# Will this change to a Trainium2 kernel pass its check?

The kernel runs 3 model parts in a row (pythia1b, helium, granmoe) on the 8 cores of one Trainium2 chip. It is written with Tile and Bass and kept as a source tree under src/, which a build step joins into one file. The check builds it, runs it in the instruction-level simulator with the race detector on, and compares the outputs with a reference. The source before the change passes.

## The change

~~~diff
--- a/src/schedule.py
+++ b/src/schedule.py
@@ -68,15 +68,17 @@
         up.tiles(k, s, LATE, (6, 7))
         s.frees(k.mark["scores"], p.q, p.k)
     with Section(k) as s:
-        k.stream.run(s, granmoe_load.cache(k, "v"))
         tables.residual(k, s)
         rotation.spread(k, s)
     rotation.emit(k)
     with Section(k) as s:
         down.tiles(k, s, LATE, EVEN)
     k.x.scatter_parts(p.recv[LATE][0][:], p.part[LATE][0][:])
+    values = granmoe_load.cache(k, "v")
     with Section(k) as s:
-        down.tiles(k, s, LATE, ODD)
+        wait(k.nc.sync, down.tiles(k, s, LATE, ODD[:4]))
+        k.stream.run(s, values[:2])
+        down.tiles(k, s, LATE, ODD[4:])
     k.x.scatter_parts(p.recv[LATE][1][:], p.part[LATE][1][:])
 def late_exchange(k):
     p = k.py
@@ -84,7 +86,10 @@
         up.tiles(k, s, EARLY, (0,))
         wait(k.nc.vector, k.mark["hid", EARLY, 0])
         fold.tile_on_dve(k, s, LATE, 0)
-        up.tiles(k, s, EARLY, (1, 2, 3))
+        up.tiles(k, s, EARLY, (1, 2))
+        wait(k.nc.sync, (k.pe, k.pe.n))
+        k.stream.run(s, granmoe_load.cache(k, "v")[2:])
+        up.tiles(k, s, EARLY, (3,))
         fold.tile_on_dve(k, s, LATE, 1)
         up.tiles(k, s, EARLY, (4,))
     for j in range(2):
@@ -93,9 +98,10 @@
     nc, p = k.nc, k.py
     with Section(k) as s:
         last = [(f, *up.product(k, s, EARLY, f)) for f in (5, 6, 7)]
-        for one in last:
+        for one in last[:2]:
             up.finish(k, s, EARLY, *one)
         gains = helium_norm.gains(k, s, 0)
+        up.finish(k, s, EARLY, *last[2])
         odd_weights(k, s, gains[0], last[-1][-1])
         gains += helium_norm.gains(k, s, 1)
         nc.scalar.preload_act_table(ACT.Sqrt)
@@ -109,7 +115,9 @@
         gate.finish(k, s, made, roots[0])
     rows.send(k, p.late_rows, p.rows[LATE])
     with Section(k) as s:
-        down.tiles(k, s, EARLY, EVEN[:4])
+        down.tiles(k, s, EARLY, EVEN)
+    k.x.scatter_parts(p.recv[EARLY][0][:], p.part[EARLY][0][:])
+    with Section(k) as s:
         helium_down.tiles(k, s, range(8))
     k.x.scatter_parts(k.he.recv[0][:], k.he.part[0][:])
     with Section(k) as s:
@@ -120,31 +128,29 @@
     marks = k.stream.run(s, helium_load.gate_up(k, 1))
     for half in range(2):
         k.mark["weights", 8 + 4 * half] = marks[2 * half:2 * half + 2]
+    for engine in (k.nc.sync, k.nc.gpsimd):
+        wait(engine, up_done)
     k.stream.run(s, helium_load.down(k) + granmoe_load.output(k))
-    wait(k.nc.gpsimd, up_done)
     wait(k.nc.sync, keys.pad(k, s))
     k.stream.run(s, granmoe_load.cache(k, "k") + granmoe_load.projections(k))
 def granmoe(k):
     p, he = k.py, k.he
     with Section(k) as s:
-        down.tiles(k, s, EARLY, EVEN[4:5])
+        down.tiles(k, s, EARLY, ODD[:1])
         helium_fold.tile(k, s, 0)
     k.x.send(k.gr.y1[:], he.own[0][:, LAST], repeat="R p t -> S p R t")
     k.x.scatter_parts(he.recv[1][:], he.part[1][:])
     with Section(k) as s:
         k.nc.scalar.preload_act_table(ACT.Sqrt)
-        down.tiles(k, s, EARLY, EVEN[5:])
-        down.tiles(k, s, EARLY, ODD[:2])
+        down.tiles(k, s, EARLY, ODD[1:5])
         h, squared = granmoe_norm.rows(k, s)
         root = granmoe_norm.root(k, s, squared)
         there = granmoe_project.emit(k, s, h, root)
-    k.x.scatter_parts(p.recv[EARLY][0][:], p.part[EARLY][0][:])
     with Section(k) as s:
-        down.tiles(k, s, EARLY, ODD[2:3])
+        down.tiles(k, s, EARLY, ODD[5:6])
         new, _ = granmoe_project.turn(k, s, there)
-        down.tiles(k, s, EARLY, ODD[3:4])
+        down.tiles(k, s, EARLY, ODD[6:])
         folded = helium_fold.tile_on_dve(k, s, 1)
-        down.tiles(k, s, EARLY, ODD[4:])
         helium_fold.arrived(k, s)
     k.x.scatter_parts(p.recv[EARLY][1][:], p.part[EARLY][1][:])
     with Section(k) as s:
~~~

## Review

The diff moves the cache v loads, the pythia down tiles of the EARLY part and the scatter of EARLY part 0 in src/schedule.py. In which order do sections, stream runs and waits stand before the change?

~~~text
$ cat -n src/schedule.py | sed -n '1,80p'
1	from src.common import rows, setup, warm
2	from src.common.exchange import Exchange
3	from src.common.kernel import Kernel
4	from src.common.names import ACT, ENG
5	from src.common.order import Section, wait
6	from src.granmoe import keys, load as granmoe_load, mix as granmoe_mix, norm as granmoe_norm, output, project as granmoe_project
7	from src.granmoe import rotation, scores as granmoe_scores
8	from src.granmoe.plan import Plan as GranmoePlan
9	from src.helium import down as helium_down, fold as helium_fold, gate, load as helium_load, norm as helium_norm
10	from src.helium.config import LAST
11	from src.helium.plan import Plan as HeliumPlan
12	from src.pythia1b import down, fold, load, mix, norm, project, scores, tables, up
13	from src.pythia1b.config import EARLY, LATE
14	from src.pythia1b.plan import Plan as PythiaPlan
15	EVEN, ODD = range(0, 16, 2), range(1, 16, 2)
16	def run(tc, ins, outs):
17	    k = Kernel(tc, ins, outs)
18	    setup.place(k)
19	    k.py, k.he, k.gr = PythiaPlan(k), HeliumPlan(k), GranmoePlan(k)
20	    targets = [*k.py.recv[LATE], *k.py.recv[EARLY], *k.py.y, k.gr.y1, *k.he.recv, k.gr.recv, k.he.rows, *k.py.rows[EARLY]]
21	    with tc.manual_schedule():
22	        setup.early(k)
23	        first_loads(k)
24	        k.x = Exchange(k, [t[:] for t in targets] + [k.py.late_rows[:, :, :, :]], 17)
25	        first_rows(k)
26	        attention_and_late_rows(k)
27	        late_exchange(k)
28	        helium(k)
29	        granmoe(k)
30	        ends(k)
31	        k.x.close()
32	    k.arena.close()
33	def first_loads(k):
34	    with Section(k) as s:
35	        load.rows(k, s)
36	        k.nc.scalar.preload_act_table(ACT.Sqrt)
37	        k.stream.batch(s, k.small[5], load.angles(k) + granmoe_load.angles(k), k.nc.scalar)
38	        k.stream.batch(s, k.small[0], k.vectors[0].loads(), k.nc.sync)
39	        k.stream.batch(s, k.small[1], k.vectors[1].loads(), k.nc.sync)
40	        wait(k.nc.gpsimd, k.mark["x", 2])
41	        s.frees(k.pool.up(k.nc.gpsimd.memset(k.py.seen[:], 0.0)), k.py.seen)
42	def first_rows(k):
43	    load.own_columns(k)
44	    with Section(k) as s:
45	        for name, marks in zip(("w_k", "w_q", "w_v"), (k.stream.run(s, w) for w in load.projections(k))):
46	            for i, mark in enumerate(marks):
47	                k.mark[name, i] = mark
48	        k.stream.run(s, load.weights(k))
49	        vectors, more = norm.emit(k, s)
50	        project.emit(k, s, vectors, more)
51	def attention_and_late_rows(k):
52	    p = k.py
53	    with Section(k) as s:
54	        k.stream.run(s, helium_load.gate_up(k, 0))
55	        rest = scores.emit(k, s)
56	        up.tiles(k, s, LATE, (0,))
57	        project.turn_values(k, s)
58	        for one in rest:
59	            scores.divide(k, s, *one)
60	        up.tiles(k, s, LATE, (1, 2))
61	        mix.turn(k, s, LATE)
62	        up.tiles(k, s, LATE, (3,))
63	        mix.values(k, s, LATE)
64	        up.tiles(k, s, LATE, (4,))
65	        mix.turn(k, s, EARLY)
66	        up.tiles(k, s, LATE, (5,))
67	        mix.values(k, s, EARLY)
68	        up.tiles(k, s, LATE, (6, 7))
69	        s.frees(k.mark["scores"], p.q, p.k)
70	    with Section(k) as s:
71	        k.stream.run(s, granmoe_load.cache(k, "v"))
72	        tables.residual(k, s)
73	        rotation.spread(k, s)
74	    rotation.emit(k)
75	    with Section(k) as s:
76	        down.tiles(k, s, LATE, EVEN)
77	    k.x.scatter_parts(p.recv[LATE][0][:], p.part[LATE][0][:])
78	    with Section(k) as s:
79	        down.tiles(k, s, LATE, ODD)
80	    k.x.scatter_parts(p.recv[LATE][1][:], p.part[LATE][1][:])
~~~

The first 80 lines gave the order: cache v was loaded at line 71, right after the section whose line 69 frees p.q and p.k, and before both LATE down sections. Lines 81 to 160 of the file are next. Where do up_done, odd_weights and the EARLY scatters stand?

~~~text
$ cat -n src/schedule.py | sed -n '81,160p'
81	def late_exchange(k):
82	    p = k.py
83	    with Section(k) as s:
84	        up.tiles(k, s, EARLY, (0,))
85	        wait(k.nc.vector, k.mark["hid", EARLY, 0])
86	        fold.tile_on_dve(k, s, LATE, 0)
87	        up.tiles(k, s, EARLY, (1, 2, 3))
88	        fold.tile_on_dve(k, s, LATE, 1)
89	        up.tiles(k, s, EARLY, (4,))
90	    for j in range(2):
91	        k.x.gather_tiles(p.y[j][:], p.own[LATE][j][:])
92	def helium(k):
93	    nc, p = k.nc, k.py
94	    with Section(k) as s:
95	        last = [(f, *up.product(k, s, EARLY, f)) for f in (5, 6, 7)]
96	        for one in last:
97	            up.finish(k, s, EARLY, *one)
98	        gains = helium_norm.gains(k, s, 0)
99	        odd_weights(k, s, gains[0], last[-1][-1])
100	        gains += helium_norm.gains(k, s, 1)
101	        nc.scalar.preload_act_table(ACT.Sqrt)
102	        wait(nc.scalar, last[-1][-1])
103	        total = helium_norm.squares(k, s)
104	        roots = []
105	        made = gate.products(k, s, gains, {
106	            6: lambda _: rows.turn(k, s, p.own[LATE], (0, 1), p.rows[LATE], p.rows[LATE][:, :, 0]),
107	            10: lambda _: roots.append(helium_norm.root(k, s, total)),
108	        })
109	        gate.finish(k, s, made, roots[0])
110	    rows.send(k, p.late_rows, p.rows[LATE])
111	    with Section(k) as s:
112	        down.tiles(k, s, EARLY, EVEN[:4])
113	        helium_down.tiles(k, s, range(8))
114	    k.x.scatter_parts(k.he.recv[0][:], k.he.part[0][:])
115	    with Section(k) as s:
116	        helium_down.tiles(k, s, range(8, 16))
117	        output.zeros(k, s)
118	def odd_weights(k, s, here, up_done):
119	    wait(k.nc.sync, here)
120	    marks = k.stream.run(s, helium_load.gate_up(k, 1))
121	    for half in range(2):
122	        k.mark["weights", 8 + 4 * half] = marks[2 * half:2 * half + 2]
123	    k.stream.run(s, helium_load.down(k) + granmoe_load.output(k))
124	    wait(k.nc.gpsimd, up_done)
125	    wait(k.nc.sync, keys.pad(k, s))
126	    k.stream.run(s, granmoe_load.cache(k, "k") + granmoe_load.projections(k))
127	def granmoe(k):
128	    p, he = k.py, k.he
129	    with Section(k) as s:
130	        down.tiles(k, s, EARLY, EVEN[4:5])
131	        helium_fold.tile(k, s, 0)
132	    k.x.send(k.gr.y1[:], he.own[0][:, LAST], repeat="R p t -> S p R t")
133	    k.x.scatter_parts(he.recv[1][:], he.part[1][:])
134	    with Section(k) as s:
135	        k.nc.scalar.preload_act_table(ACT.Sqrt)
136	        down.tiles(k, s, EARLY, EVEN[5:])
137	        down.tiles(k, s, EARLY, ODD[:2])
138	        h, squared = granmoe_norm.rows(k, s)
139	        root = granmoe_norm.root(k, s, squared)
140	        there = granmoe_project.emit(k, s, h, root)
141	    k.x.scatter_parts(p.recv[EARLY][0][:], p.part[EARLY][0][:])
142	    with Section(k) as s:
143	        down.tiles(k, s, EARLY, ODD[2:3])
144	        new, _ = granmoe_project.turn(k, s, there)
145	        down.tiles(k, s, EARLY, ODD[3:4])
146	        folded = helium_fold.tile_on_dve(k, s, 1)
147	        down.tiles(k, s, EARLY, ODD[4:])
148	        helium_fold.arrived(k, s)
149	    k.x.scatter_parts(p.recv[EARLY][1][:], p.part[EARLY][1][:])
150	    with Section(k) as s:
151	        rows.turn(k, s, he.own, (0, 1), he.rows, he.rows[:, :, :, 0], folded)
152	        folded = fold.tile(k, s, EARLY, 0)
153	    rows.send_tiles(k, he.rows)
154	    with Section(k) as s:
155	        turned = keys.pairs(k, s, range(12))
156	        wait(k.nc.sync, turned[5])
157	        rows.turn(k, s, p.own[EARLY], (0,), p.rows[EARLY][0], p.rows[EARLY][0][:, :, 0], folded)
158	        there = granmoe_scores.emit(k, s, turned)
159	        folded = fold.tile(k, s, EARLY, 1)
160	        there = granmoe_mix.turn(k, s, there)
~~~

The first 80 lines name GranmoePlan, HeliumPlan and PythiaPlan through imports at lines 8, 11 and 14. The pythia plan places the tiles of the down product. Which memory do part, recv and the weights of p share, and which tiles lie over p.q and p.k?

~~~text
$ cat -n src/pythia1b/plan.py | sed -n '1,80p'
1	from src.common.names import BF, F32, P
2	from src.pythia1b.config import FF_TILES, HALF, K, Q, ROWS
3	class Plan:
4	    def __init__(self, k):
5	        a = k.arena.place
6	        self.w_k = a("early", 0, "w_k", [P, K, 256], BF, (0, 2))
7	        self.w_q = a("early", 8192, "w_q", [P, K, 256], BF, (0, 2))
8	        self.w_v = a("early", 16384, "w_v", [P, K, 256], BF, (0, 2))
9	        self.x = [a("early", 24576 + 4096 * i, f"x{i}", [P, 2048], BF, (0, 1)) for i in range(3)]
10	        self.xt = a("early", 36864, "xt", [P, K, ROWS], BF, (1, 2))
11	        self.ha = a("early", 49152, "ha", [P, K, ROWS + 2], BF, (1, 2))
12	        self.hm = a("hm", 0, "hm", [P, K, ROWS + 2], BF, (1, 6))
13	        self.w_o = a("mlp", 0, "w_o", [P, 2, 2048], BF, (0, 10))
14	        self.w_up = [a("mlp", 8192 * (1 + i), f"w_up{i}", [P, 4, 1024], BF, (0, 6)) for i in range(4)]
15	        self.w_down = [a("mlp", 8192 * (5 + i), f"w_down{i}", [P, 2, 2048], BF, (0, 10)) for i in range(4)]
16	        self.stats = a("att", 14208, "stats", [P, 2, 4, 6], F32, (1, 2))
17	        self.sums = a("att", 14400, "sums", [P, 2], F32, (1, 2))
18	        self.junk = a("att", 5376, "junk", [P, 2048], BF, (1, 1))
19	        self.mv = a("att", 14496, "mv", [P, 2, 3], F32, (1, 2))
20	        self.var = a("att", 14528, "var", [P, 2, 2], F32, (1, 2))
21	        self.split = a("att", 14560, "split", [P, 2, 2, 3], BF, (1, 2))
22	        self.mean = a("part", 6144, "mean_bc", [P, ROWS], F32, (2, 8))
23	        self.root = a("part", 7680, "root_bc", [P, ROWS], F32, (2, 8))
24	        self.tmp = [a("part", 9216 + 1536 * i, f"tmp{i}", [P, ROWS], F32, (2, 2)) for i in range(2)]
25	        self.pre = [a("part", 9216 + 768 * i, f"pre{i}", [P, HALF], F32, (3, 8)) for i in range(4)]
26	        self.folded = a("const", 1632, "folded", [P, 14, 2], F32, (2, 6))
27	        self.up_bias = a("const", 1760, "up_bias", [P, FF_TILES, 2], F32, (2, 6))
28	        self.soft = a("const", 1536, "soft", [Q, 4, 4], F32, (3, 4))
29	        self.bias = a("const", 1600, "bias_od", [P, 2], F32, (0, 11))
30	        self.xc = a("att", 2304, "xc", [P, 3, 256], BF, (1, 6))
31	        self.angle_rows = a("att", 1536, "angle_rows", [Q, 2, P], BF, (0, 1))
32	        self.angles = a("part", 2048, "angles", [Q, 4, 4, 32], BF, (0, 2))
33	        self.xct = a("att", 0, "xct", [P, 2, ROWS], BF, (0, 11))
34	        self.cos = a("att", 3840, "cos", [64, ROWS], BF, (0, 2))
35	        self.sin = a("att", 4608, "sin", [64, ROWS], BF, (0, 2))
36	        self.k = a("att", 5376, "k", [P, 2, ROWS], BF, (2, 4))
37	        self.q = a("att", 6912, "q", [P, 2, ROWS], BF, (2, 4))
38	        self.v = a("att", 8448, "v", [P, 3, 256], BF, (2, 4))
39	        self.vt = a("part", 0, "vt", [P, 2, ROWS], BF, (2, 4))
40	        self.turn = a("att", 9984, "turn", [64, 2, ROWS], F32, (2, 2))
41	        self.p = [a("att", 9984 + 768 * i, f"p{i}", [Q, ROWS], BF, (3, 4)) for i in range(4)]
42	        self.pt = [a("att", 3840, "pt_early", [P, 2, HALF], BF, (4, 4)), a("att", 13056, "pt_late", [P, 3, HALF], BF, (4, 4))]
43	        self.mix = [a("att", 1536, "mix_early", [P, 2, HALF], BF, (4, 10)), a("att", 4608, "mix_late", [P, 2, HALF], BF, (4, 5))]
44	        self.hid = [[a("hid", 3072 * (1 - h) + 384 * f, f"hid{h}{f}", [P, HALF], BF, (4, 5) if h else (6, 10)) for f in range(FF_TILES)] for h in range(2)]
45	        self.part = [[a("part", 3072 * j, f"part{h}{j}", [P, 8, HALF], BF, (5, 6) if h else (9, 11)) for j in range(2)] for h in range(2)]
46	        self.recv = [None, [a("late", 3072 * j, f"recv1{j}", [P, 8, HALF], BF, (0, 6)) for j in range(2)]]
47	        self.recv[0] = [a(*at, f"recv0{j}", [P, 8, HALF], BF, life) for j, (at, life) in enumerate(((("att", 2304), (7, 11)), (("mlp", 24576), (10, 11))))]
48	        self.y = [a("late", 6144 + 3072 * j, f"y{j}", [P, 8, HALF], BF, (0, 10)) for j in range(2)]
49	        self.own = [[a("small", 6144 + 768 * (1 - h) + 384 * j, f"own{h}{j}", [P, HALF], BF, (5, 11)) for j in range(2)] for h in range(2)]
50	        self.seen = a("const", 1824, "seen", [1, 16], BF, (0, 1))
51	        self.acc = [a("early", 29824, "acc0", [P, 4, HALF], F32, (10, 10)), a("early", 56320, "acc1", [P, 4, HALF], F32, (6, 6))]
52	        self.rows = [[a("mlp", 16384 + 4096 * j, f"rows0{j}", [Q, 2, 8, P], BF, (10, 11)) for j in range(2)], a("small", 8448, "rows1", [Q, 2, 1, 256], BF, (6, 11))]
53	        self.late_rows = k.nc.dram_tensor("late_rows", [Q, 2, 8, 256], BF)
~~~

Lines 36-37 put k and q at att 5376 and 6912 with phases 2 to 4; line 45 puts EARLY's part tiles at part 0 and 3072 for phases 9 to 11, and line 47 puts recv00 at att 2304 from phase 7. Which helium tiles share the areas part, att, mlp or early with these?

~~~text
$ cat -n src/helium/plan.py | sed -n '1,50p'
1	from src.common.names import BF, F32, P
2	from src.helium.config import FF, ROWS, UNITS
3	class Plan:
4	    def __init__(self, k):
5	        a = k.arena.place
6	        self.w_gate = [a("early", 28160 * j, f"w_gate{j}", [P, 8, UNITS], BF, (3, 8)) for j in range(2)]
7	        self.w_up = [a("early", 28160 * j + 14080, f"h_w_up{j}", [P, 8, UNITS], BF, (3, 8)) for j in range(2)]
8	        self.w_down = [a("mlp", 8192 * (1 + i), f"h_w_down{i}", [P, 2, 2048], BF, (8, 9)) for i in range(3)]
9	        self.w_down.append(a("mlp", 32768, "h_w_down3", [P, 1, 2048], BF, (8, 9)))
10	        self.g = [a("early", 56320 + 768 * i, f"g{i}", [P, ROWS], F32, (8, 8)) for i in range(2)]
11	        self.u = [a("early", 57856 + 768 * i, f"u{i}", [P, ROWS], F32, (8, 8)) for i in range(2)]
12	        self.root = a("early", 59392, "root", [P, ROWS], F32, (8, 8))
13	        self.sq = [a("hm", 9216 + 1536 * i, f"sq{i}", [P, 4, ROWS], BF, (8, 8)) for i in range(2)]
14	        self.acc = [a("small", at, f"h_acc{i}", [P, 2, ROWS], F32, (8, 8)) for i, at in enumerate((9472, 1408))]
15	        self.sums = a("small", 11008, "h_sums", [P, ROWS], BF, (8, 8))
16	        self.seen = a("small", 9472, "h_seen", [1, 16], BF, (10, 10))
17	        self.h = [a("part", 3072 * j, f"h{j}", [P, 8, ROWS], BF, (8, 8)) for j in range(2)]
18	        self.hid = [a("hid", 384 * f, f"h_hid{f}", [P, ROWS], BF, (8, 9)) for f in range(len(FF))]
19	        self.part = [a("part", 6144 + 3072 * j, f"h_part{j}", [P, 8, ROWS], BF, (9, 10)) for j in range(2)]
20	        self.recv = [a("late", 3072 * j, f"h_recv{j}", [P, 8, ROWS], BF, (9, 11)) for j in range(2)]
21	        self.own = [a("small", 7680 + 384 * j, f"h_own{j}", [P, ROWS], BF, (10, 11)) for j in range(2)]
22	        self.rows = a("mlp", 8192, "h_rows", [96, 2, 2, 8, P], BF, (10, 11))
~~~

The first read printed the import of GranmoePlan at line 8 of src/schedule.py, and the diff moves cache v. The earlier results gave the pythia and helium places. Where do cache v, cache k, the granmoe projections and output weights lie, and in which phases?

~~~text
$ cat -n src/granmoe/plan.py | sed -n '1,70p'
1	from src.common.names import BF, F32, P
2	from src.granmoe.config import K, KEYS, PAIRS, ROWS
3	class Plan:
4	    def __init__(self, k):
5	        a = k.arena.place
6	        self.w_q = a("tail", 0, "g_w_q", [P, K, P], BF, (0, 10))
7	        self.w_kv = a("tail", 2048, "g_w_kv", [P, K, P], BF, (0, 10))
8	        self.rot = a("tail", 4096, "g_rot", [P, 3, P], BF, (0, 10))
9	        self.sel = a("small", 384, "g_sel", [P, 2, P], BF, (0, 6))
10	        self.swp = a("small", 896, "g_swp", [P, 2, P], BF, (0, 6))
11	        self.angles = a("tail", 4864, "g_angles", [P, 64], BF, (5, 6))
12	        self.angle_row = a("tail", 4992, "g_angle_row", [1, 64], BF, (0, 6))
13	        self.w_o = a("mlp", 36864, "g_w_o", [P, 1024], BF, (8, 10))
14	        self.keys = [a("hm", 3072 * j, f"g_keys{j}", [P, 24, 64], BF, (8, 9)) for j in range(3)]
15	        self.v = [a("att", 5376 + 3072 * j, f"g_v{j}", [P, 24, 64], BF, (5, 10)) for j in range(3)]
16	        self.kt = a("early", 0, "g_kt", [P, PAIRS, KEYS], BF, (9, 10))
17	        self.y1 = a("small", 0, "g_y1", [P, K, ROWS], BF, (0, 11))
18	        self.sq = a("early", 14720, "g_sq", [P, K, ROWS], BF, (10, 10))
19	        self.h = a("early", 15104, "g_h", [P, K, ROWS], BF, (10, 10))
20	        self.root = a("early", 15488, "g_root", [P, ROWS], F32, (10, 10))
21	        self.qkv = a("early", 15584, "g_qkv", [P, 2, ROWS], BF, (10, 10))
22	        self.qb = a("early", 15680, "g_qb", [P, PAIRS * 52], BF, (10, 10))
23	        self.vn = a("early", 16928, "g_vn", [ROWS, 64], BF, (10, 10))
24	        self.p = a("early", 17056, "g_p", [48, KEYS], BF, (10, 10))
25	        self.pt = a("early", 17728, "g_pt", [P, 3, 48], BF, (10, 10))
26	        self.mix = a("early", 18016, "g_mix", [P, ROWS], BF, (10, 10))
27	        self.y2 = a("early", 18112, "g_y2", [P, K, ROWS], BF, (11, 11))
28	        self.rows = a("early", 18496, "g_rows", [ROWS, 1024], BF, (11, 11))
29	        self.soft = a("early", 20544, "g_soft", [48, 4], F32, (10, 10))
30	        self.recv = a("small", 3072, "g_recv", [P, 8, 192], BF, (0, 11))
~~~

The diff calls granmoe_load.cache(k, "v") twice, using values[:2] of the first result and [2:] of the second, and it puts helium_load.down behind waits for up_done on sync and gpsimd. Onto which tiles do the loads that cache returns go?

~~~text
$ cat -n src/granmoe/load.py | sed -n '1,60p'
1	from src.common.names import P
2	from src.granmoe.config import TILES
3	def tiles(ap):
4	    return ap.rearrange("(k p) n -> p k n", p=P)
5	def angles(k):
6	    t = k.gr.angle_row
7	    return [(t, t[:, 32 * i:32 * i + 32], k.ins[name][0:1, :]) for i, name in enumerate(("granmoe_cos", "granmoe_sin"))]
8	def projections(k):
9	    p = k.gr
10	    return [(p.w_q, p.w_q[:], tiles(k.ins["granmoe_w_q"][:, :])),
11	            (p.w_kv, p.w_kv[:, :, 0:64], tiles(k.ins["granmoe_w_k"][:, :])),
12	            (p.w_kv, p.w_kv[:, :, 64:128], tiles(k.ins["granmoe_w_v"][:, :]))]
13	def cache(k, which):
14	    tensors = k.gr.keys if which == "k" else k.gr.v
15	    src = k.ins[f"granmoe_{which}_past"]
16	    return [(tensors[j], tensors[j][0:n], src[:, 0, P * j:P * j + n, :].rearrange("b p e -> p b e")) for j, n in TILES]
17	def output(k):
18	    return [(k.gr.w_o, k.gr.w_o[:], k.ins["granmoe_w_o"][:, :])]
~~~

The diff takes the return value of down.tiles(k, s, LATE, ODD[:4]) as a mark for wait on sync and moves EARLY down tiles between sections. What does tiles return, which weight tiles does it use, and what depends on the tile number?

~~~text
$ cat -n src/pythia1b/down.py | sed -n '1,60p'
1	from src.common import evacuate, matmul
2	from src.common.names import P
3	from src.pythia1b.config import FF_TILES, HALF, HEAD_TILES
4	def tile(k, s, half, d, engine):
5	    nc, p = k.nc, k.py
6	    bank = k.banks.next(s)
7	    cols = slice(d * P, (d + 1) * P)
8	    pairs = [(p.w_o[:, m, cols], p.mix[half][:, m, :]) for m in range(HEAD_TILES)]
9	    pairs += [(p.w_down[f // 2][:, f % 2, cols], p.hid[half][f][:]) for f in range(FF_TILES)]
10	    done = matmul.group(k, bank, bank.f[:, 0:HALF], pairs)
11	    there = evacuate.copy(k, engine or (nc.scalar if d // 2 % 2 else nc.vector), bank, done, p.part[half][d % 2][:, d // 2, :], bank.f[:, 0:HALF])
12	    s.frees(there, p.part[half][d % 2])
13	    k.mark["down"] = there
14	    return done
15	def tiles(k, s, half, which, engine=None):
16	    p = k.py
17	    for d in which:
18	        done = tile(k, s, half, d, engine)
19	    s.frees(done, p.w_o, *p.w_down, p.mix[half], *p.hid[half])
20	    return done
~~~

The diff splits up.tiles and moves up.finish of last[2] behind helium_norm.gains, and uses k.pe and k.pe.n as a mark. What do product and finish allocate, emit and return, and on which engines?

~~~text
$ cat -n src/pythia1b/up.py | sed -n '1,60p'
1	from src.common import matmul
2	from src.common.names import ACT, ALU, P
3	from src.common.order import wait
4	from src.pythia1b import norm
5	from src.pythia1b.config import HALF, K, LATE, columns
6	def product(k, s, half, f):
7	    p = k.py
8	    bank = k.banks.next(s)
9	    first = columns(half).start
10	    n = HALF + 2 if half == LATE else HALF
11	    pairs = [(p.w_up[c // 4][:, c % 4, f * P:(f + 1) * P], p.hm[:, c, first:first + n]) for c in range(K)]
12	    done = matmul.group(k, bank, bank.f[:, 0:n], pairs)
13	    s.frees(done, p.hm, *p.w_up)
14	    return bank, done
15	def finish(k, s, half, f, bank, done):
16	    nc, p = k.nc, k.py
17	    pre, kept, m = p.pre[f % 4], p.folded[:, 6 + f, :], None
18	    if half == LATE:
19	        wait(nc.vector, done)
20	        m = k.dve.up(nc.vector.tensor_tensor(out=kept, in0=bank.f[:, HALF:HALF + 2], in1=p.up_bias[:, f, :], op=ALU.add))
21	        s.frees(m, p.up_bias)
22	    m = norm.centre(k, bank, done, HALF, columns(half), pre, kept[:, 0:1], m, k.mark.get(("pre", f % 4)))
23	    wait(nc.scalar, m)
24	    there = k.act.up(nc.scalar.activation(out=p.hid[half][f][:], in_=pre[:], func=ACT.Gelu_apprx_tanh, bias=kept[:, 1:2], scale=1.0))
25	    k.mark["hid", half, f] = k.mark["pre", f % 4] = there
26	    s.frees(there, p.hid[half][f], pre, p.folded)
27	    s.frees(m, p.mean, p.root, p.folded)
28	def tiles(k, s, half, which):
29	    for f in which:
30	        finish(k, s, half, f, *product(k, s, half, f))
~~~

Plan lines show that helium h_w_down0 to 2 and w_down3 lie in mlp over pythia w_up0 to 3, and that cache v (att 5376 on) lies over k, q, v, p and pt_late; down.tiles returns a PE mark. Which code places these areas and orders their reuse, and where is the stream defined?

~~~text
$ grep -rnE '^class |^    def |add_dep|\.wait\(|def wait|wait_op|\.free|release|alloc_sem|semaphore\(' src/common
src/common/evacuate.py:6:        bank.free = k.act.up(engine.copy(out=out, in_=in_))
src/common/evacuate.py:8:        bank.free = k.dve.up(engine.tensor_copy(out=out, in_=in_))
src/common/evacuate.py:9:    return bank.free
src/common/evacuate.py:13:        bank.free = k.act.up(engine.activation(out=out, in_=in_, func=ACT.Identity, bias=column, scale=1.0))
src/common/evacuate.py:15:        bank.free = k.dve.up(engine.tensor_scalar_add(out, in_, column))
src/common/evacuate.py:16:    return bank.free
src/common/evacuate.py:24:    bank.free = k.dve.up(inst)
src/common/evacuate.py:25:    return bank.free
src/common/evacuate.py:28:    bank.free = k.dve.up(k.nc.vector.tensor_scalar(out=out, in0=in_, scalar1=column, scalar2=factor, op0=ALU.add, op1=ALU.mult))
src/common/evacuate.py:29:    return bank.free
src/common/transpose.py:4:    wait(nc.tensor, bank.free, *marks)
src/common/warm.py:6:    wait(k.nc.tensor, bank.free)
src/common/warm.py:9:    bank.free = k.pe.up(inst)
src/common/arena.py:15:class Arena:
src/common/arena.py:16:    def __init__(self, nc):
src/common/arena.py:26:    def close(self):
src/common/arena.py:28:    def place(self, region, at, name, shape, dtype, phases):
src/common/banks.py:2:class Bank:
src/common/banks.py:3:    def __init__(self, nc, i):
src/common/banks.py:7:        self.free = None
src/common/banks.py:8:class Banks:
src/common/banks.py:9:    def __init__(self, nc):
src/common/banks.py:12:    def next(self, section):
src/common/banks.py:17:    def hold(self, section, n):
src/common/banks.py:21:    def release(self, held):
src/common/stream.py:3:class Stream:
src/common/stream.py:4:    def __init__(self, k):
src/common/stream.py:9:    def load(self, s, tensor, dst, src, queue=None):
src/common/stream.py:15:        s.frees(self.last[i], tensor)
src/common/stream.py:17:    def batch(self, s, count, loads, queue):
src/common/stream.py:20:        s.frees(mark, *(tensor for tensor, _, _ in loads))
src/common/stream.py:22:    def run(self, s, loads):
src/common/order.py:1:class Count:
src/common/order.py:2:    def __init__(self, tc, name):
src/common/order.py:3:        self.name, self.sem = name, tc.alloc_semaphore(name)
src/common/order.py:7:    def up(self, inst, after=None, by=1):
src/common/order.py:9:            inst.wait_op(after[0].sem, after[1] - after[0].entry, "sem-ge")
src/common/order.py:19:def wait(engine, *marks):
src/common/order.py:25:class Section:
src/common/order.py:26:    def __init__(self, k):
(70 lines in all)
~~~

The grep pointed to src/common/order.py for Count, wait and Section, and to src/common/stream.py and arena.py for loads and areas. The loads and tiles moved by the diff stand in Sections, and the diff adds calls of wait. How do wait, a Count mark with its entry, and Section with frees translate into semaphore waits?

~~~text
$ cat -n src/common/order.py | sed -n '1,60p'
1	class Count:
2	    def __init__(self, tc, name):
3	        self.name, self.sem = name, tc.alloc_semaphore(name)
4	        self.n = 0
5	        self.entry = 0
6	        self.seen = {}
7	    def up(self, inst, after=None, by=1):
8	        if after is not None and after[1] > after[0].entry:
9	            inst.wait_op(after[0].sem, after[1] - after[0].entry, "sem-ge")
10	        inst.then_inc(self.sem, by)
11	        self.n += by
12	        return self, self.n
13	def flat(marks):
14	    for mark in marks:
15	        if isinstance(mark, list):
16	            yield from flat(mark)
17	        elif mark is not None:
18	            yield mark
19	def wait(engine, *marks):
20	    for mark in flat(marks):
21	        count, value = mark
22	        if value > count.entry and value > count.seen.get(engine, 0):
23	            engine.wait_ge(count.sem, value - count.entry)
24	            count.seen[engine] = value
25	class Section:
26	    def __init__(self, k):
27	        self.k, self.done, self.last, self.constants = k, {}, {}, {}
28	    def __enter__(self):
29	        for count in self.k.counts:
30	            count.entry = count.n
31	            count.seen = {}
32	        self.guard = self.k.tc.tile_critical(done=self.done)
33	        self.guard.__enter__()
34	        self.banks = {}
35	        self.k.section = self
36	        return self
37	    def frees(self, mark, *tensors):
38	        count, value = mark
39	        assert value > count.entry, "a mark from before this section"
40	        for t in tensors:
41	            before = self.last.get((t.name, count.name))
42	            self.last[t.name, count.name] = (count, max(value, before[1] if before else 0), t)
43	    def __exit__(self, *exc):
44	        if exc[0] is None:
45	            for bank in self.banks.values():
46	                for mark in flat([bank.free]):
47	                    if mark[1] > mark[0].entry:
48	                        self.frees(mark, bank.tensor)
49	            for count, value, t in self.last.values():
50	                self.done.setdefault((count.sem, value - count.entry), []).append(t[:])
51	            for count in self.k.counts:
52	                if count.n > count.entry:
53	                    self.done.setdefault((count.sem, count.n - count.entry), [])
54	            if self.done:
55	                self.done[next(iter(self.done))].extend(t[:] for t in self.constants.values())
56	            self.k.section = None
57	        return self.guard.__exit__(*exc)
~~~

Section shows marks are counted from each section's entry and that a mark at or below entry emits no wait. The grep pointed to src/common/stream.py:3-22. The waits that the diff adds or moves name sync and gpsimd; which queues does run use, does it rotate over another engine, and what marks does it return?

~~~text
$ cat -n src/common/stream.py | sed -n '1,40p'
1	from src.common.order import Count, wait
2	LANES = 8
3	class Stream:
4	    def __init__(self, k):
5	        self.nc = k.nc
6	        self.lanes = [Count(k.tc, f"lane{i}") for i in range(LANES)]
7	        self.last = [None] * LANES
8	        self.turn = 0
9	    def load(self, s, tensor, dst, src, queue=None):
10	        i = self.turn % LANES
11	        self.turn += 1
12	        queue = queue or self.nc.sync
13	        wait(queue, self.last[i])
14	        self.last[i] = self.lanes[i].up(queue.dma_start(out=dst, in_=src), by=16)
15	        s.frees(self.last[i], tensor)
16	        return self.last[i]
17	    def batch(self, s, count, loads, queue):
18	        for _, dst, src in loads:
19	            mark = count.up(queue.dma_start(out=dst, in_=src), by=16)
20	        s.frees(mark, *(tensor for tensor, _, _ in loads))
21	        return mark
22	    def run(self, s, loads):
23	        return [self.load(s, tensor, dst, src) for tensor, dst, src in loads]
~~~

Line 20 of src/schedule.py lists the receive targets and line 24 makes Exchange with 17. The diff puts the EARLY scatter 0 ahead of the helium scatters and the y1 send. Are the semaphores of a transfer its own, and does any count or slot depend on that order?

~~~text
$ cat -n src/common/exchange.py | sed -n '1,80p'
1	from concourse import bass
2	from concourse.replica_groups import get_cc_xor_peer_info
3	from src.common.names import CORES, ENG
4	ALL = [list(range(CORES))]
5	ARMS = 128
6	class Exchange:
7	    def __init__(self, k, targets, slots):
8	        self.k = k
9	        self.guard = k.tc.collective(replica_groups=ALL, shared_outs=targets, sems=slots)
10	        self.cc = self.guard.__enter__()
11	        self.slot = 0
12	    def close(self):
13	        self.guard.__exit__(None, None, None)
14	    def send(self, dst, src, **pattern):
15	        sem = self.cc.sems[self.slot]
16	        self.slot += 1
17	        inc = self.cc.remote_dma_broadcast_einops(dst, src, remote_sem=sem, **pattern)
18	        self.cc.wait_inc(sem, inc, acquire=[dst])
19	    def scatter_parts(self, dst, src):
20	        self.send(dst, src, rearrange="R p S t -> S p R t")
21	    def gather_tiles(self, dst, src):
22	        self.send(dst, src, repeat="R p t -> S p R t")
23	    def send_home(self, whole, pairs):
24	        sem = self.cc.sems[self.slot]
25	        self.slot += 1
26	        for arm in self.k.tc.SwitchCoreId([ENG.Pool], n=ARMS):
27	            rank = arm.logical % CORES
28	            if rank:
29	                peer = get_cc_xor_peer_info(arm.logical, rank)
30	                to = dict(rid=peer.peer_routing_id, pnc=peer.peer_pid, write_sem=sem.sem)
31	                pieces = [([bass.Src(src)], [bass.Dst(dst, **to)]) for dst, src in pairs(rank)]
32	                self.cc.remote_dma_fused([bass.RemoteDMATransfer(dma_engine_mask=peer.peer_dma_mask, pieces=pieces)])
33	            else:
34	                masks = (get_cc_xor_peer_info(arm.logical + r, r).peer_dma_mask for r in range(1, CORES))
35	                self.cc.wait_inc(sem, sum(mask.bit_count() for mask in masks), acquire=[whole])
36	    def at_home(self, *engines):
37	        for arm in self.k.tc.SwitchCoreId(engines, n=ARMS):
38	            if arm.logical % CORES == 0:
39	                yield
~~~

Stream.load uses nc.sync unless a queue is given, and run gives none, so the sync wait covers each moved load. Exchange.send takes a fresh slot per transfer, so the new send order shares no count. Open as unread: helium_norm.gains, keys.pad, arena.py, users of k.mark["down"].

## Verdict

1. The change delays the cache v loads, moves up.finish of tile 7 behind gains(0), waits for up_done before helium's down loads, and sends EARLY part 0 sooner.
2. Heaviest risk: h_w_down0 to 3 and g_w_o lie in mlp 8192 to 38912, over w_up0 to 3, which up.product reads. Before, the explicit wait of sync in odd_weights ahead of those loads was for gains[0]; finish of tile 7 ahead of it on the vector engine likely covered this. Now sync waits for up_done, the PE mark of product 7, before those loads; stream.run issues on sync. Closed.
3. gpsimd's wait for up_done still precedes keys.pad. Closed as to order.
4. Cache v lies at att 5376 to 14592 over q, k, v, p and pt_late, of phase 4 or earlier; the loads now come later still. Their sync waits name PE marks of the same section, after entry. Closed.
5. EARLY part 0 (part 0 to 3072) follows the gate section that uses h0. recv00 (att 2304 to 5376) lies over xc and mix_late. A sender has needed y from all cores, hence their LATE folds, likely after their last reads. Likely closed.
6. Each send takes its own slot, in program order; no count is shared. Closed.
7. Open: gains' banks and const use, and k.mark["down"], were not read. The three products hold three banks and pre, mean and root are placed until phase 8, so these weigh little. It passes.

Forecast: passes.

## The check

~~~text
tile_stack_pythia1b_helium_granmoe.py: 49 modules, 1523 lines
Relative error of output 0 in the simulator: 3.685e-03
Relative error of output 1 in the simulator: 4.546e-03
Relative error of output 2 in the simulator: 4.608e-03
1 passed
~~~

## What the pass rests on

The check passed with all three outputs compared. The file src/helium/norm.py, imported at line 9 of src/schedule.py, stayed unread and holds gains, whose first mark sync waits for. On which engine does gains(0) run, and does its mark cover product 7 without the added sync wait?

~~~text
$ cat -n src/helium/norm.py | sed -n '1,50p'
1	from src.common import rms, setup
2	from src.common.names import ACT, ALU
3	from src.common.order import wait
4	from src.helium.config import EPS, K, ROWS
5	def gains(k, s, j):
6	    nc, p = k.nc, k.he
7	    marks = [k.dve.up(nc.vector.tensor_scalar_mul(p.h[j][:, r, :], k.py.y[j][:, r, :], k.col("helium_g_m", 2 * r + j))) for r in range(8)]
8	    s.frees(marks[-1], k.py.y[j])
9	    return marks
10	def squares(k, s):
11	    nc, p = k.nc, k.he
12	    read, total = [None, None], None
13	    for c in range(4):
14	        j, r = divmod(4 * c, 8)
15	        sq, acc = p.sq[c % 2], p.acc[min(c, 1)]
16	        wait(nc.scalar, read[c % 2])
17	        there = k.act.up(nc.scalar.activation(out=sq[:], in_=k.py.y[j][:, r:r + 4, :], func=ACT.Square))
18	        s.frees(there, k.py.y[j])
19	        wait(nc.vector, there, total)
20	        read[c % 2] = total = k.dve.up(nc.vector.tensor_tensor(out=acc[:], in0=sq[:, 0:2, :], in1=sq[:, 2:4, :], op=ALU.add))
21	        if c:
22	            total = k.dve.up(nc.vector.tensor_tensor(out=p.acc[0][:], in0=p.acc[0][:], in1=acc[:], op=ALU.add), after=total)
23	    total = k.dve.up(nc.vector.tensor_tensor(out=p.sums[:], in0=p.acc[0][:, 0, :], in1=p.acc[0][:, 1, :], op=ALU.add), after=total)
24	    s.frees(total, *p.sq, *p.acc)
25	    return total
26	def root(k, s, total):
27	    p = k.he
28	    bank = k.banks.next(s)
29	    done = rms.add_squares(k, bank.f[:, 0:ROWS], [p.sums[:]], True, True, bank.free, total)
30	    s.frees(done, p.sums)
31	    there = rms.inverse_root(k, bank, done, bank.f[:, 0:ROWS], p.root[:], 128 * K, setup.eps_column(k, EPS), ACT.Silu)
32	    s.frees(there, p.root)
33	    return there
~~~

Line 9 of src/schedule.py imports load from src/helium as helium_load, and odd_weights runs gate_up, then down. Which tile does each of the loads of src/helium/load.py write, and in what order?

~~~text
$ grep -rnE . src/helium/load.py
1:from src.common.names import P
2:def tiles(ap):
3:    return ap.rearrange("(k p) n -> p k n", p=P)
4:def gate_up(k, j):
5:    both = ((k.he.w_gate[j], "helium_w_gate"), (k.he.w_up[j], "helium_w_up"))
6:    return [(t, t[:, r:r + 4, :], k.ins[name][:, :].rearrange("(r j p) n -> j p r n", j=2, p=P)[j, :, r:r + 4, :]) for r in (0, 4) for t, name in both]
7:def down(k):
8:    p, w = k.he, k.ins["helium_w_down"]
9:    loads = [(p.w_down[i], p.w_down[i][:], tiles(w[256 * i:256 * i + 256, :])) for i in range(3)]
10:    return loads + [(p.w_down[3], p.w_down[3][0:112, 0, :], w[768:880, :])]
~~~

gains in src/helium/norm.py lines 5 to 9 runs on the vector engine alone, and line 9 there returns its marks; finish of tile 7 now follows it, so gains[0] does not imply product 7. src/helium/load.py lines 7 to 10 write h_w_down0 to 3. Does the check fail once sync skips up_done?

The sync wait for up_done orders helium's down loads and the granmoe w_o load after the matmuls of up.product for tile 7. Those loads write mlp bytes 8192 to 38912, which w_up0 to w_up3 hold. Without it, the explicit wait left to sync in odd_weights ahead of them is for gains[0] on the vector engine, which in the changed order follows the finishes of tiles 5 and 6 but precedes that of tile 7. The loads and the last reads of w_up are then unordered, so the race detector should report a race between a DMA write on sync and a matmul read on PE.

~~~diff
--- a/src/schedule.py
+++ b/src/schedule.py
@@ -128,7 +128,7 @@
     marks = k.stream.run(s, helium_load.gate_up(k, 1))
     for half in range(2):
         k.mark["weights", 8 + 4 * half] = marks[2 * half:2 * half + 2]
-    for engine in (k.nc.sync, k.nc.gpsimd):
+    for engine in (k.nc.gpsimd,):
         wait(engine, up_done)
     k.stream.run(s, helium_load.down(k) + granmoe_load.output(k))
     wait(k.nc.sync, keys.pad(k, s))
~~~

Likely a data race: RaceCondition between a DMA load of h_w_down (mlp, over w_up) issued on sync and a PE matmul of up.product for tile 7 that reads w_up.

~~~text
tile_stack_pythia1b_helium_granmoe.py: 49 modules, 1523 lines
E   concourse.bass_interp.WorkerRaceCondition: Worker process crashed during simulation: 1 (exit code 1), 2 (exit code 1), 3 (exit code 1), 4 (exit code 1), 5 (exit code 1), 6 (exit code 1), 7 (exit code 1), 8 (exit code 1)
E   Worker 1 raised bass_rust.RaceCondition: Single-core race (core 0)
E   WRITE(timed_kernel/h_w_down0_198) without proper synchronization with prior op READ(timed_kernel/w_up0_113) which is PE instruction #655, but this WRITE is only synchronized with PE instructions through #654. The current op is SDMA packets on HWDGE queue of SP (qSPDynamicHW) engines 0,1,2,3,4,5,6,7,8,9,10,11,12,13,14,15 (#44 on engine 0).
E   Prior Instruction I-1589 :  PE Matmult wait:S[act]>=48 out=[dt.float32@bank3_set:[[512, 128], [1, 192]]] in=[dt.bfloat16@timed_kernel/hm_111_set:[[6176, 128], [1, 192]], dt.bfloat16@timed_kernel/w_up0_113_set+896:[[4096, 128], [1, 128]]] start_tensor_calc=True stop_tensor_calc=False tile_size=(128, 128) tile_position=(0, 0)  layer=timed_kernel
E   Current Instruction I-1634 :  SP DMACopy wait:S[pe]>=64 out=[dt.bfloat16@timed_kernel/h_w_down0_198_set:[[4096, 128], [2048, 2], [1, 2048]]] in=[dt.bfloat16@helium_w_down_set:[[2048, 128], [262144, 2], [1, 2048]]] queue=qSPDynamicHW mode=Copy oob_is_err=True cce_op=AluOpType.bypass single_packet=False ant_dge_precooked=True  update:S[lane0]+=16 layer=timed_kernel
E   Prior READ AP: PhysicalAccessPattern(ap=[[4096, 128], [1, 128]], offset=896, dtype=dt.bfloat16, dynamic_ap_info=None, memref='timed_kernel/w_up0_113', memsetref='timed_kernel/w_up0_113_set', shape_register=None, bass_ap=None)
E   Current WRITE AP: PhysicalAccessPattern(ap=[[4096, 128], [2048, 2], [1, 2048]], offset=0, dtype=dt.bfloat16, dynamic_ap_info=None, memref='timed_kernel/h_w_down0_198', memsetref='timed_kernel/h_w_down0_198_set', shape_register=None, bass_ap=None)
E   Shadow view of prior READ:771
E   Shadow view of current WRITE:1209
E   Prior Instruction Traceback:
E     File "test_sim_stack_pythia1b_helium_granmoe.py", line 1161, in test_tile_stack_pythia1b_helium_granmoe
E       _rtest()
E     File "test_sim_stack_pythia1b_helium_granmoe.py", line 867, in test_tile_stack_pythia1b_helium_granmoe
E       _ret = tile_stack_pythia1b_helium_granmoe_kernel(tc, ins, outs)
E     File "src/main.py:15, in tile_stack_pythia1b_helium_granmoe_kernel
E       schedule__run(tc, ins, outs)
E     File "src/schedule.py:28, in schedule__run
E       schedule__helium(k)
E     File "src/schedule.py:100, in schedule__helium
E       last = [(f, *pythia1b_up__product(k, s, pythia1b_config__EARLY, f)) for f in (5, 6, 7)]
E     File "src/pythia1b/up.py:12, in pythia1b_up__product
E       done = common_matmul__group(k, bank, bank.f[:, 0:n], pairs)
E     File "src/common/matmul.py:7, in common_matmul__group
E       inst = nc.tensor.matmul(out, lhsT=left, rhs=right, start=i == 0, stop=i == last)
E   Current Instruction Traceback:
E     File "test_sim_stack_pythia1b_helium_granmoe.py", line 1161, in test_tile_stack_pythia1b_helium_granmoe
E       _rtest()
E     File "test_sim_stack_pythia1b_helium_granmoe.py", line 867, in test_tile_stack_pythia1b_helium_granmoe
E       _ret = tile_stack_pythia1b_helium_granmoe_kernel(tc, ins, outs)
E     File "src/main.py:15, in tile_stack_pythia1b_helium_granmoe_kernel
E       schedule__run(tc, ins, outs)
E     File "src/schedule.py:28, in schedule__run
E       schedule__helium(k)
E     File "src/schedule.py:105, in schedule__helium
E       schedule__odd_weights(k, s, gains[0], last[-1][-1])
E     File "src/schedule.py:133, in schedule__odd_weights
E       k.stream.run(s, helium_load__down(k) + granmoe_load__output(k))
E     File "src/common/stream.py:23, in run
E       return [self.load(s, tensor, dst, src) for tensor, dst, src in loads]
E     File "src/common/stream.py:14, in load
E       self.last[i] = self.lanes[i].up(queue.dma_start(out=dst, in_=src), by=16)
E   caused by RuntimeError: in instruction I-1634: OpDebugInfo(OpDebugInfoData { op_name: None, tensorizer_id: None, filename: Some("tile_stack_pythia1b_helium_granmoe.py"), lineno: Some(187), bass_funcname: Some("common_stream__Stream.load"), kernel_name: Some("test_tile_stack_pythia1b_helium_granmoe:timed_kernel"), 
E   (The other workers' errors are in this exception's `raised`, and on stderr.)
1 failed
~~~

## Why

In src/helium/plan.py, h_w_down0 to h_w_down3 lie in mlp over the w_up tiles of src/pythia1b/plan.py. The change queues finish of tile 7 after gains(0), so gains[0], the vector-engine mark for which sync waits, no longer follows that finish. In odd_weights, sync now also waits for up_done, the PE mark of product 7, before helium's down loads. With that sync wait removed, the run failed with RaceCondition: the write of h_w_down0 was synchronized with PE only through instruction #654, while #655 read w_up0. The runs do not isolate the moved cache loads or the earlier EARLY scatter.

In these runs, the loads over w_up held with finish of tile 7 ahead of gains[0], or with sync waiting for up_done, and failed with neither.

Read before the verdict: src/schedule.py:1-80, src/schedule.py:81-160, src/pythia1b/plan.py:1-80, src/helium/plan.py:1-50, src/granmoe/plan.py:1-70, src/granmoe/load.py:1-60, src/pythia1b/down.py:1-60, src/pythia1b/up.py:1-60, src/common/order.py:1-60, src/common/stream.py:1-40, src/common/exchange.py:1-80.
